# Will this change to a Trainium2 kernel pass its check?

The kernel runs 3 model parts in a row (fastc, vitl, phimoe) on the 8 cores of one Trainium2 chip. It is written with Tile and Bass and kept as a source tree under src/, which a build step joins into one file. The check builds it, runs it in the instruction-level simulator with the race detector on, and compares the outputs with a reference. The source before the change passes.

## The change

~~~diff
--- a/src/common/exchange.py
+++ b/src/common/exchange.py
@@ -1,5 +1,6 @@
 from contextlib import contextmanager
 from concourse import mybir
+from concourse.replica_groups import get_cc_xor_peer_info
 from src.common.engines import whole
 from src.common.names import EVERYONE
 class Opened:
@@ -10,10 +11,25 @@
             sem = next(self.sems)
             inc = self.cc.remote_dma_broadcast_einops(out, src, remote_sem=sem, sizes=sizes, exact_deps=True, **{kind: pattern})
             self.cc.wait_inc(sem, inc, acquire=[out])
+    def gather(self, m, out, src):
+        sem = next(self.sems)
+        for arm in m.tc.SwitchCoreId([mybir.EngineType.Pool], n=128):
+            chip, rank = arm.logical // 8 * 8, arm.logical % 8
+            peers = [get_cc_xor_peer_info(chip + r, r) for r in range(1, 8)]
+            if rank:
+                to = peers[rank - 1]
+                self.cc.remote_dma(out[:, rank, :], src, remote_sem=sem, pid=to.peer_pid, routing_id=to.peer_routing_id, dma_engine_mask=to.peer_dma_mask)
+            else:
+                self.cc.wait_entry_barrier(synchronizes=[out])
+                self.cc.wait_inc(sem, sum(p.peer_dma_mask.bit_count() for p in peers), acquire=[out])
 @contextmanager
 def opened(m, outs, sends, stream=None):
     with m.tc.collective(replica_groups=EVERYONE, shared_outs=outs, sems=sends, stream=stream) as cc:
         yield Opened(cc)
+def on_core_0(m, engine):
+    for arm in m.tc.SwitchCoreId([engine], n=128):
+        if arm.logical % 8 == 0:
+            yield
 def aside(m, behind, *moves):
     with opened(m, [out for out, *_ in moves], len(moves), "aside") as cc:
         if behind:
--- a/src/common/memory.py
+++ b/src/common/memory.py
@@ -87,6 +87,7 @@
     "ph_tiles16": (211520, "keys", "keys"),
     "ph_rot": (211648, "keys", "pattend"),
     "ph_avg": (14912, "keys", "pattend"),
+    "ph_ones": (15168, "keys", "pattend"),
     "vl_mixT": (22528, "project", "project"),
     "vl_xb": (31744, "project", "leave"),
     "vl_n_stats": (37888, "project", "project"),
@@ -107,8 +108,8 @@
     "ph_xT": (45312, "pattend", "pattend"),
     "ph_c": (45568, "pattend", "pattend"),
     "ph_sq": (46080, "pattend", "pattend"),
-    "ph_var": (46336, "pattend", "pattend"),
-    "ph_root": (46400, "pattend", "pattend"),
+    "ph_diag": (46336, "pattend", "pattend"),
+    "ph_root": (46400, "keys", "pattend"),
     "ph_cn": (46464, "pattend", "pattend"),
     "ph_scaled": (46976, "pattend", "pattend"),
     "ph_hT": (48000, "pattend", "pattend"),
--- a/src/common/names.py
+++ b/src/common/names.py
@@ -4,5 +4,6 @@
 ACT = mybir.ActivationFunctionType
 ALU = mybir.AluOpType
 AXIS_X = mybir.AxisListType.X
+SP = mybir.EngineType.SP
 EVERYONE = [list(range(8))]
 
--- a/src/phimoe/attend.py
+++ b/src/phimoe/attend.py
@@ -18,8 +18,7 @@
     s_new = dve.did(nc.vector.tensor_tensor(h.s_new[:, :], ps, h.mask[:, :], ALU.add))
     dve.wait(pe.did(last))
     sT = dve.did(nc.vector.tensor_copy(out=h.sT[:, :, :], in_=by_key.rearrange("p t h b -> p t (h b)")))
-    own.up(32 - own.t)
-    m.act.did(nc.scalar.activation(out=h.stats[:, 7:8], in_=m.const.half[0:64, 0:1], func=ACT.Exp))
+    own.down(2)
     pe.wait(sT)
     for t in range(2):
         last = nc.tensor.transpose(m.arena.bank(6)[0:64, 256 + t * 128 : 384 + t * 128], h.sT[:, t, :], h.ident32[:, :])
@@ -61,16 +60,14 @@
     with section(m, "ph_attend") as done:
         own.begin(done)
         qk, v_new = qkv(m, h, own, rows(m, h, own))
-        own.up(1)
         Pn = softmax(m, h, *scores(m, h, own, qk, v_new))
-        own.down(12)
+        own.down(9)
         made = mix(m, h, own, Pn, v_new)
-        done.at(m.pe.now(), m.const.ident, h.shares, h.avg, h.xT, h.sq, h.hT, h.wq, h.wk, h.wv, h.rot, h.raw, h.qk, h.keys, h.sT, h.ident32,
+        done.at(m.pe.now(), m.const.ident, h.shares, h.avg, h.ones, h.diag, h.xT, h.sq, h.hT, h.wq, h.wk, h.wv, h.rot, h.raw, h.qk, h.keys, h.sT, h.ident32,
                 h.Pn, h.vT, h.v_new, h.PT, h.PT_new, h.values, m.arena.pairs[3])
-        done.at(made, h.xT, h.c, h.sq, h.res, h.var, h.root, h.cn, h.cols.cols, h.scaled, h.hT, h.raw, h.qk, h.sT, h.s_new, h.mask, h.stats,
+        done.at(made, h.xT, h.c, h.sq, h.res, h.root, h.diag, h.ident32, h.cn, h.cols.cols, h.scaled, h.hT, h.raw, h.qk, h.sT, h.s_new, h.mask, h.stats,
                 h.P, h.Pn, h.PT, h.PT_new, h.mix, m.arena.pairs[3])
         done.act = [h.vT, h.v_new, h.P, h.s_new, h.stats, m.const.half, m.arena.pairs[3]]
-        done.pool = [h.var, h.root, m.const.half]
-        own.down(2)
+        done.pool = [h.root, m.const.half]
         own.end()
 
--- a/src/phimoe/leave.py
+++ b/src/phimoe/leave.py
@@ -8,7 +8,7 @@
         own.begin(done)
         for j in range(2):
             nc.tensor.matmul(ps[:, 128 * j : 128 * j + 128], lhsT=h.res[:, j, :], rhs=m.const.ident[:, :], start=j == 0, stop=False)
-        own.down(48 - 32 * own.piece + 16 - own.k)
+        own.down(20)
         by_half = h.mix_all[:, :, :].rearrange("p (v a) (h b) -> p a v h b", a=2, b=OWN)
         for a, (line, copy) in enumerate(((m.dve, nc.vector.tensor_copy), (act, nc.scalar.copy))):
             out = h.mixT[:, :, :].rearrange("p (v h) (a b) -> p a v h b", v=4, a=2)[:, a]
@@ -22,9 +22,10 @@
         act.did(nc.scalar.copy(out=h.y2[:, :], in_=ps))
         done.at(ready, h.res, h.mixT, h.wo, m.const.ident, m.arena.pairs[3])
         done.act = [h.y2, m.arena.pairs[3]]
+        own.down(12)
         own.end()
 def mix_to_all(h):
     return to_all(h.mix_all[:, :, :], h.mix[:, :], "R p f -> S p R f")
-def y2_to_all(h):
-    return to_all(h.y2_all[:, :].rearrange("p (r f) -> p r f", f=256), h.y2[:, :], "R p f -> S p R f")
+def y2_of_all(h):
+    return h.y2_all[:, :].rearrange("p (r f) -> p r f", f=256)
 
--- a/src/phimoe/prepare.py
+++ b/src/phimoe/prepare.py
@@ -7,7 +7,9 @@
         g, r = nc.vector, h.cols.n - 2
         cos, sin = h.cols.cols[:, r : r + 1], h.cols.cols[:, r + 1 : r + 2]
         pool.did(nc.gpsimd.tensor_copy(out=h.ident32[:, :], in_=c.ident[:, :]))
-        pool.did(nc.gpsimd.memset(h.avg[:, :], 1 / 1024))
+        for t, value in ((h.avg, 1 / 1024), (h.root, 1.0)):
+            pool.did(nc.gpsimd.memset(t[:, :], value))
+        dve.did(g.memset(h.ones[:, :], 1.0))
         for j in range(4):
             self.tiles = dve.did(g.tensor_copy(out=h.tiles16[:, j, :], in_=c.ident[0:OWN, 0:OWN]))
         dve.wait(h.cols.turn(m, 5))
@@ -33,6 +35,6 @@
         constants.mask(m, h)
         done.pe = [h.keys, h.cols.rows, h.tiles16, m.const.ident, *m.arena.pairs[0:3]]
         done.act = [h.keys, m.arena.pairs[0], m.arena.pairs[1]]
-        done.dve = [h.cols.cols, h.mask, h.rot, h.tiles16, h.keys, m.const.ident, m.const.minus, m.arena.pairs[1], m.arena.pairs[2]]
-        done.pool = [h.ident32, h.avg, m.const.ident]
+        done.dve = [h.ones, h.cols.cols, h.mask, h.rot, h.tiles16, h.keys, m.const.ident, m.const.minus, m.arena.pairs[1], m.arena.pairs[2]]
+        done.pool = [h.ident32, h.avg, h.root, m.const.ident]
 
--- a/src/phimoe/qkv.py
+++ b/src/phimoe/qkv.py
@@ -1,3 +1,4 @@
+from src.common.names import ACT
 from src.phimoe.config import OWN
 def qkv(m, h, own, ready):
     nc, pe, act, dve = m.nc, m.pe, m.act, m.dve
@@ -9,6 +10,8 @@
         ps = raw_ps[:, j * OWN : (j + 1) * OWN] if j < 5 else v_ps
         for k in range(16):
             t = nc.tensor.matmul(ps, lhsT=w[:, k, c : c + 128], rhs=hT[:, k, :], start=k == 0, stop=k == 15)
+        if j == 3:
+            own.up(2)
         if j > 3:
             ready.append(pe.did(t))
     dve.wait(ready[0])
@@ -23,5 +26,8 @@
     pv = m.arena.bank16(7)[0:OWN, 128:256]
     pe.wait(vT)
     act.wait(pe.did(nc.tensor.transpose(pv, h.vT[:, :], m.const.ident[:, :])))
-    return qk, act.did(nc.scalar.copy(out=h.v_new[:, :], in_=pv))
+    v_new = act.did(nc.scalar.copy(out=h.v_new[:, :], in_=pv))
+    own.up(32 - own.t)
+    act.did(nc.scalar.activation(out=h.stats[:, 7:8], in_=m.const.half[0:64, 0:1], func=ACT.Exp))
+    return qk, v_new
 
--- a/src/phimoe/rows.py
+++ b/src/phimoe/rows.py
@@ -13,28 +13,32 @@
     dve.wait(pe.did(last))
     t = dve.did(nc.vector.tensor_copy(out=h.xT[:, :, :], in_=y1[:, :, m.ds(half * OWN, OWN)]))
     own.up(1)
-    def mean(c, x, tick):
-        out = m.arena.bank(7)[:, c : c + OWN]
-        pe.wait(tick)
-        for k in range(8):
-            last = nc.tensor.matmul(out, lhsT=h.avg[:, :], rhs=x[:, k, :], start=k == 0, stop=k == 7)
-        return out, pe.did(last)
+    mean = m.arena.bank(7)[:, 0:OWN]
+    pe.wait(t)
+    for k in range(8):
+        last = nc.tensor.matmul(mean, lhsT=h.avg[:, :], rhs=h.xT[:, k, :], start=k == 0, stop=k == 7)
+    dve.wait(pe.did(last))
     by_row = lambda x: x.unsqueeze(1).to_broadcast(one)
-    out, t = mean(0, h.xT, t)
-    dve.wait(t)
-    centered = dve.did(nc.vector.tensor_tensor(h.c[:, :, :], h.xT[:, :, :], by_row(out), ALU.subtract))
-    dve.wait(centered)
+    dve.wait(dve.did(nc.vector.tensor_tensor(h.c[:, :, :], h.xT[:, :, :], by_row(mean), ALU.subtract)))
     squares = dve.did(nc.vector.tensor_tensor(h.sq[:, :, :], h.c[:, :, :], h.c[:, :, :], ALU.mult))
     dve.did(nc.vector.tensor_copy(out=h.res[:, :, :], in_=y1[:, m.ds((m.pid_dve & 3) * 2, 2), :]))
     own.up(2)
-    out, t = mean(OWN, h.sq, squares)
-    dve.wait(t)
-    pool.wait(dve.did(nc.vector.tensor_scalar(h.var[:, :], out, EPS, None, ALU.add)))
-    dve.wait(pool.did(nc.gpsimd.tensor_tensor(h.root[:, :], h.var[:, :], m.const.half[:, 0:1].to_broadcast([128, OWN]), ALU.pow)))
-    dve.wait(dve.did(nc.vector.tensor_tensor(h.cn[:, :, :], h.c[:, :, :], by_row(h.root[:, :]), ALU.mult)))
+    var = m.arena.bank(7)[0:OWN, 32:33]
+    pe.wait(squares)
+    for k in range(8):
+        last = nc.tensor.matmul(var, lhsT=h.sq[:, k, :], rhs=h.avg[:, 0:1], start=k == 0, stop=k == 7)
+    dve.wait(pe.did(last))
+    pool.wait(dve.did(nc.vector.tensor_scalar(h.root[0:OWN, 0:1], var, EPS, None, ALU.add)))
+    dve.wait(pool.did(nc.gpsimd.tensor_tensor(h.root[:, 1:2], h.root[:, 0:1], m.const.half[:, 0:1], ALU.pow)))
+    diag = dve.did(nc.vector.tensor_scalar(h.diag[:, :], h.ident32[0:OWN, 0:OWN], h.root[0:OWN, 1:2], None, ALU.mult))
+    own.up(3)
+    roots = m.arena.bank(7)[:, 64 : 64 + OWN]
+    pe.wait(diag)
+    dve.wait(pe.did(nc.tensor.matmul(roots, lhsT=h.ones[:, :], rhs=h.diag[:, :], start=True, stop=True)))
+    dve.wait(dve.did(nc.vector.tensor_tensor(h.cn[:, :, :], h.c[:, :, :], by_row(roots), ALU.mult)))
     gain, bias = (h.cols.cols[:, 16 * j : 16 * j + 16].rearrange("p (c k) -> p c k", c=2).unsqueeze(3).to_broadcast(wide) for j in range(2))
     dve.wait(dve.did(nc.vector.tensor_tensor(h.scaled[:, :, :, :], h.cn[:, :, :].unsqueeze(1).to_broadcast(wide), gain, ALU.mult)))
     t = dve.did(nc.vector.tensor_tensor(h.hT[:, :, :, :], h.scaled[:, :, :, :], bias, ALU.add))
-    own.up(4)
+    own.up(3)
     return t
 
--- a/src/phimoe/state.py
+++ b/src/phimoe/state.py
@@ -25,8 +25,9 @@
         self.xT = at("ph_xT", [128, 8, OWN], BF16)
         self.c = at("ph_c", [128, 8, OWN], F32)
         self.sq = at("ph_sq", [128, 8, OWN], BF16)
-        self.var = at("ph_var", [128, OWN], F32)
-        self.root = at("ph_root", [128, OWN], F32)
+        self.root = at("ph_root", [128, 2], F32)
+        self.diag = at("ph_diag", [OWN, OWN], F32)
+        self.ones = at("ph_ones", [OWN, 128], F32)
         self.cn = at("ph_cn", [128, 8, OWN], F32)
         self.res = at("ph_res", [128, 2, ROWS], BF16)
         self.scaled = at("ph_scaled", [128, 2, 8, OWN], F32)
--- a/src/schedule.py
+++ b/src/schedule.py
@@ -1,6 +1,5 @@
-from src.common.engines import section
-from src.common.exchange import aside, in_written_order, opened
-from src.common.names import BF16
+from src.common.exchange import aside, in_written_order, on_core_0, opened
+from src.common.names import BF16, SP
 from src.common.stream import Stream
 from src.fastc import attend as fc_attend
 from src.fastc.conv import conv
@@ -11,7 +10,7 @@
 from src.fastc.start import Meanwhile, load_small, start
 from src.fastc.state import Fastc
 from src.phimoe import attend as ph_attend
-from src.phimoe.leave import leave, mix_to_all, y2_to_all
+from src.phimoe.leave import leave, mix_to_all, y2_of_all
 from src.phimoe.prepare import prepare
 from src.phimoe.rows import shares_to_all
 from src.phimoe.state import Phimoe
@@ -20,8 +19,7 @@
 from src.vitl.enter import enter
 from src.vitl.fold import Fold, fold_bias_now
 from src.vitl.last import last_mlp
-from src.vitl.mlp import Own
-from src.vitl.mlp import to_rows as y1_to_rows
+from src.vitl.mlp import Own, rest
 from src.vitl.project import last_to_all, project, turn_bias
 from src.vitl.state import Vitl
 def fastc(m, f, v, h, stream):
@@ -68,30 +66,34 @@
     with opened(m, [h.shares[:, :, :]], 1) as cc:
         last_mlp(m, v, h, own)
         cc.send(shares_to_all(h))
-    stream.start(16, behind=(h.last_got,))
-    stream.start(17, 15, behind=(h.shares,))
+    stream.start(16, 17, 15, behind=(h.shares,))
     return own
 def phimoe(m, v, h, own):
+    store = m.nc.sync.dma_start
+    rows = m.outs[1][:, :].rearrange("(r p) f -> p r f", p=128)
+    def y1_out(i):
+        cols = slice(PIECES[i][0], PIECES[i][0] + PIECES[i][1])
+        store(out=rows[:, 0, cols], in_=v.y1[i][:, :])
+        store(out=rows[:, 1:8, cols], in_=h.y1_all[i][:, 1:8, :])
     with opened(m, [h.mix_all[:, :, :]], 1) as cc:
         ph_attend.attend(m, h, own)
         cc.send(mix_to_all(h))
+    with opened(m, [h.y1_all[0][:, :, :]], 1, "aside") as cc:
+        rest(m, v, own, 32 - own.k)
+        cc.gather(m, h.y1_all[0][:, :, :], v.y1[0][:, :])
     with opened(m, [h.y2_all[:, :]], 1) as cc:
         leave(m, h, own)
-        cc.send(y2_to_all(h))
-    rows = m.outs[1][:, :].rearrange("(r p) f -> p r f", p=128)
-    out = lambda i, first, width: m.nc.sync.dma_start(out=rows[:, :, first : first + width], in_=h.y1_all[i][:, :, :])
-    aside(m, (), y1_to_rows(v, h, 0))
-    aside(m, (), y1_to_rows(v, h, 1))
-    with opened(m, [h.y1_all[2][:, :, :]], 1, "aside") as cc:
-        with section(m, "vl_rest") as done:
-            own.begin(done)
-            own.down(32 - own.k)
-            own.end()
-        cc.send(y1_to_rows(v, h, 2))
-    out(0, *PIECES[0][0:2])
-    m.nc.sync.dma_start(out=m.outs[2][:, :], in_=h.y2_all[:, :])
-    for i in (1, 2):
-        out(i, *PIECES[i][0:2])
+        cc.gather(m, y2_of_all(h), h.y2[:, :])
+    with opened(m, [h.y1_all[i][:, :, :] for i in (1, 2)], 2, "aside") as cc:
+        cc.gather(m, h.y1_all[1][:, :, :], v.y1[1][:, :])
+        rest(m, v, own, 32)
+        cc.gather(m, h.y1_all[2][:, :, :], v.y1[2][:, :])
+    for _ in on_core_0(m, SP):
+        y1_out(0)
+        store(out=m.outs[2][:, 0:256], in_=h.y2[:, :])
+        store(out=m.outs[2][:, 256:2048], in_=h.y2_all[:, 256:2048])
+        y1_out(1)
+        y1_out(2)
 def run(m):
     y0_all = m.nc.dram_tensor("y0_all", [1280, 512], BF16)
     stream = Stream(m)
--- a/src/vitl/mlp.py
+++ b/src/vitl/mlp.py
@@ -1,5 +1,4 @@
-from src.common.engines import Banks
-from src.common.exchange import to_all
+from src.common.engines import Banks, section
 from src.common.names import ACT, ALU
 from src.common.norms import in_turn
 from src.vitl.config import PIECES, SLOPE
@@ -45,6 +44,9 @@
                 made = m.dve.did(nc.vector.scalar_tensor_tensor(y1[:, :], ps, 1 / SLOPE, v.xb[:, first : first + width], ALU.mult, ALU.add))
                 self.use(made, y1, v.xb, pair)
                 self.piece += 1
-def to_rows(v, h, i):
-    return to_all(h.y1_all[i][:, :, :], v.y1[i][:, :], "R p f -> S p R f")
+def rest(m, v, own, n):
+    with section(m, "vl_rest") as done:
+        own.begin(done)
+        own.down(n)
+        own.end()
 
~~~

## Review

The diff moves ph_root to live from keys, adds ph_ones at 15168 and replaces ph_var by ph_diag in src/common/memory.py. What offsets and lifetimes do the ph_, vl_ and fc_ entries of that table have around those bytes?

~~~text
$ grep -rnE '"[a-z0-9]+_[A-Za-z0-9_]+": \((4[0-9]{4}|3[0-9]{4}|1[0-9]{4}|[0-9]{1,4}),|PHASES|ORDER' src/common/memory.py
12:    "fc_early_rows": (2048, "start", "ffn1"),
13:    "fc_taps_rows": (3072, "start", "ffn1"),
14:    "fc_rows": (2432, "start", "heads"),
15:    "fc_bias_rows": (4096, "start", "ffn2"),
16:    "fc_angles": (9216, "start", "ffn1"),
17:    "fc_mix_got": (16000, "start", "conv"),
18:    "fc_n_stats": (18048, "start", "out"),
19:    "fc_n_mv": (18112, "start", "out"),
20:    "fc_n_rstd": (18144, "start", "out"),
21:    "fc_n_xn0": (18176, "start", "out"),
22:    "fc_n_xn1": (19200, "start", "out"),
23:    "fc_mask": (32704, "start", "conv"),
24:    "fc_xin": (32768, "start", "ffn1"),
27:    "fc_early_cols": (2304, "ffn1", "ffn1"),
28:    "fc_cols": (2688, "ffn1", "ffn2"),
29:    "fc_taps_cols": (3328, "ffn1", "ffn1"),
30:    "fc_trig": (8192, "ffn1", "ffn1"),
31:    "fc_x": (9856, "ffn1", "out"),
34:    "fc_trigT": (30784, "ffn1", "heads"),
35:    "fc_rot": (31424, "ffn1", "heads"),
36:    "fc_hid": (34816, "ffn1", "ffn1", "ffn2", "ffn2"),
37:    "fc_wqk": (40960, "ffn1", "heads"),
41:    "fc_raw": (32768, "heads", "heads"),
42:    "fc_straight": (35328, "heads", "heads"),
43:    "fc_turned": (36608, "heads", "heads"),
44:    "fc_qk": (49152, "heads", "attend"),
47:    "fc_mix_send": (13952, "attend", "conv"),
48:    "fc_PT0": (32768, "attend", "attend"),
49:    "fc_PT1": (36224, "attend", "attend"),
52:    "fc_bc_g_out": (6144, "conv", "out"),
53:    "fc_bc_b_out": (7168, "conv", "out"),
54:    "fc_gate": (32768, "conv", "conv"),
55:    "fc_u": (35456, "conv", "conv"),
62:    "vl_V": (13952, "ffn2", "vattend"),
64:    "fc_y00": (40960, "ffn2", "vattend"),
65:    "vl_qT": (43008, "ffn2", "vattend"),
66:    "vl_kT": (47104, "ffn2", "vattend"),
70:    "fc_cT0": (16064, "out", "enter"),
71:    "fc_cT1": (16704, "out", "enter"),
72:    "fc_y01": (41984, "out", "vattend"),
(88 lines in all)
~~~

The grep answered only for part of the table: vl_V at 13952 lives ffn2 to vattend, and the output was cut before the ph_ entries. What do the entries from line 58 on say of the tiles beside 14912, 15168, 46336 and 46400 during keys?

~~~text
$ cat -n src/common/memory.py | sed -n '58,137p'
58	    "vl_rows": (208896, "conv", "ffn2"),
59	    "vl_bv": (209984, "conv", "out"),
60	    "ph_rows": (210496, "conv", "keys"),
61	    "ph_flag": (209440, "conv", "mlp"),
62	    "vl_V": (13952, "ffn2", "vattend"),
63	    "vl_b_o": (25600, "ffn2", "project"),
64	    "fc_y00": (40960, "ffn2", "vattend"),
65	    "vl_qT": (43008, "ffn2", "vattend"),
66	    "vl_kT": (47104, "ffn2", "vattend"),
67	    "vl_cols": (209152, "ffn2", "project"),
68	    "vl_ba16": (209920, "ffn2", "out"),
69	    "vl_bv2": (210240, "ffn2", "enter"),
70	    "fc_cT0": (16064, "out", "enter"),
71	    "fc_cT1": (16704, "out", "enter"),
72	    "fc_y01": (41984, "out", "vattend"),
73	    "vl_bias": (209952, "out", "enter"),
74	    "vl_c": (2048, "enter", "enter"),
75	    "vl_rinv": (209536, "enter", "vattend"),
76	    "vl_up2": (12288, "enter", "enter"),
77	    "vl_b_up": (12544, "enter", "mlp"),
78	    "vl_PT0": (2048, "vattend", "vattend"),
79	    "vl_PT1": (6144, "vattend", "vattend"),
80	    "vl_mix_send": (18432, "vattend", "project"),
81	    "vl_mix_got": (20480, "vattend", "mlp"),
82	    "vl_xr": (24576, "vattend", "project"),
83	    "vl_b_down": (35840, "vattend", "project"),
84	    "ph_cols": (210752, "keys", "pattend"),
85	    "ident32": (210944, "keys", "pattend"),
86	    "ph_mask": (211456, "keys", "pattend"),
87	    "ph_tiles16": (211520, "keys", "keys"),
88	    "ph_rot": (211648, "keys", "pattend"),
89	    "ph_avg": (14912, "keys", "pattend"),
90	    "vl_mixT": (22528, "project", "project"),
91	    "vl_xb": (31744, "project", "leave"),
92	    "vl_n_stats": (37888, "project", "project"),
93	    "vl_n_mv": (37952, "project", "project"),
94	    "vl_n_rstd": (37984, "project", "project"),
95	    "vl_n_xn0": (38016, "project", "project"),
96	    "vl_hT": (40096, "project", "pattend"),
97	    "ph_last_send": (43008, "project", "mlp"),
98	    "ph_last_got": (51200, "project", "mlp"),
99	    "vl_hid0": (2048, "mlp", "leave"),
100	    "vl_hid1": (4096, "mlp", "leave"),
101	    "vl_hid2": (6144, "mlp", "leave"),
102	    "vl_hid3": (8192, "mlp", "leave"),
103	    "ph_last_x": (43520, "mlp", "mlp"),
104	    "ph_last_hid": (44544, "mlp", "mlp"),
105	    "ph_share": (44800, "mlp", "pattend"),
106	    "ph_shares": (55296, "mlp", "pattend"),
107	    "ph_xT": (45312, "pattend", "pattend"),
108	    "ph_c": (45568, "pattend", "pattend"),
109	    "ph_sq": (46080, "pattend", "pattend"),
110	    "ph_var": (46336, "pattend", "pattend"),
111	    "ph_root": (46400, "pattend", "pattend"),
112	    "ph_cn": (46464, "pattend", "pattend"),
113	    "ph_scaled": (46976, "pattend", "pattend"),
114	    "ph_hT": (48000, "pattend", "pattend"),
115	    "ph_res": (48512, "pattend", "leave"),
116	    "ph_raw": (48640, "pattend", "pattend"),
117	    "ph_qk": (48800, "pattend", "pattend"),
118	    "ph_vT": (48960, "pattend", "pattend"),
119	    "ph_v_new": (48992, "pattend", "pattend"),
120	    "ph_sT": (49248, "pattend", "pattend"),
121	    "ph_s_new": (49760, "pattend", "pattend"),
122	    "ph_P": (49824, "pattend", "pattend"),
123	    "ph_Pn": (12288, "pattend", "pattend"),
124	    "ph_PT": (12832, "pattend", "pattend"),
125	    "ph_PT_new": (13088, "pattend", "pattend"),
126	    "ph_stats": (13216, "pattend", "pattend"),
127	    "ph_mix": (13248, "pattend", "leave"),
128	    "ph_mix_all": (59392, "pattend", "leave"),
129	    "vl_y10": (10240, "leave", "leave"),
130	    "vl_y11": (11264, "leave", "leave"),
131	    "vl_y12": (11776, "leave", "leave"),
132	    "ph_mixT": (13376, "leave", "leave"),
133	    "ph_y2": (14400, "leave", "leave"),
134	    "ph_y2_all": (51200, "leave", "leave"),
135	}
136	def verify(sizes):
137	    index = STAGES.index
~~~

Lines 65 and 89 show vl_qT starting at 43008 until vattend and ph_avg at 14912; the section order was not shown. With ph_root resized and ph_diag and ph_ones added in src/phimoe/state.py by the diff, what shapes and memory do y1_all and y2_all have there?

~~~text
$ cat -n src/phimoe/state.py | sed -n '1,70p'
1	from src.common.columns import Columns
2	from src.common.names import BF16, F32
3	from src.common.memory import FIXED_AT, RING_AT, SLOT
4	from src.phimoe.config import OWN, ROWS
5	from src.vitl.config import PIECES
6	class Phimoe:
7	    def __init__(self, m, stream):
8	        at, i = m.arena.at, m.ins
9	        self.cols = Columns(m, "ph", [(k, i["phimoe_" + k]) for k in ("g_a", "b_a")], spare=2)
10	        self.ident32 = at("ident32", [128, 128], F32)
11	        self.mask = at("ph_mask", [64, OWN], F32)
12	        self.tiles16 = at("ph_tiles16", [OWN, 4, OWN], BF16)
13	        self.rot = at("ph_rot", [128, 128], BF16)
14	        self.keys, self.values = (m.arena.on("ph_" + n, [128, OWN, 2, 128], BF16, FIXED_AT + b) for n, b in (("keys", 0), ("values", 8192)))
15	        self.flag = at("ph_flag", [128, 1], F32)
16	        self.avg = at("ph_avg", [128, 128], BF16)
17	        self.last_send = at("ph_last_send", [128, 8, ROWS], BF16)
18	        self.last_got = at("ph_last_got", [128, 8, 8 * ROWS], BF16)
19	        self.last_hid = at("ph_last_hid", [128, 4, ROWS], BF16)
20	        self.last_x = at("ph_last_x", [128, 8 * ROWS], F32)
21	        self.share = at("ph_share", [128, 8 * ROWS], BF16)
22	        self.shares = at("ph_shares", [128, 8, 8 * ROWS], BF16)
23	        self.y1_all = [m.arena.on(f"ph_y1_all{i}", [128, 8, width], BF16, RING_AT + 2 * SLOT + 16 * first)
24	                       for i, (first, width, _) in enumerate(PIECES)]
25	        self.xT = at("ph_xT", [128, 8, OWN], BF16)
26	        self.c = at("ph_c", [128, 8, OWN], F32)
27	        self.sq = at("ph_sq", [128, 8, OWN], BF16)
28	        self.var = at("ph_var", [128, OWN], F32)
29	        self.root = at("ph_root", [128, OWN], F32)
30	        self.cn = at("ph_cn", [128, 8, OWN], F32)
31	        self.res = at("ph_res", [128, 2, ROWS], BF16)
32	        self.scaled = at("ph_scaled", [128, 2, 8, OWN], F32)
33	        self.hT = at("ph_hT", [128, 2, 8, OWN], BF16)
34	        self.raw = at("ph_raw", [128, 5, OWN], BF16)
35	        self.qk = at("ph_qk", [128, 5, OWN], BF16)
36	        self.vT = at("ph_vT", [128, OWN], BF16)
37	        self.v_new = at("ph_v_new", [OWN, 128], BF16)
38	        self.sT = at("ph_sT", [128, 2, 64], F32)
39	        self.s_new = at("ph_s_new", [64, OWN], F32)
40	        self.P = at("ph_P", [64, 272], F32)
41	        self.Pn = at("ph_Pn", [64, 272], BF16)
42	        self.PT = at("ph_PT", [128, 2, 64], BF16)
43	        self.PT_new = at("ph_PT_new", [OWN, 64], BF16)
44	        self.stats = at("ph_stats", [64, 8], F32)
45	        self.mix = at("ph_mix", [128, 64], BF16)
46	        self.mix_all = at("ph_mix_all", [128, 8, 64], BF16)
47	        self.mixT = at("ph_mixT", [128, 16, ROWS], BF16)
48	        self.y2 = at("ph_y2", [ROWS, 256], BF16)
49	        self.y2_all = at("ph_y2_all", [ROWS, 2048], BF16)
50	        self.wq = stream.add("ph_wq", 16, 0, i["phimoe_w_q"])
51	        self.wk, self.wv, self.wo = (stream.add("ph_w" + c, 17, b, i["phimoe_w_" + c]) for c, b in (("k", 0), ("v", 4096), ("o", 8192)))
52	    def load(self, m, done):
53	        q, i = m.nc.sync, m.ins
54	        for t, k in ((self.keys, "phimoe_k_past"), (self.values, "phimoe_v_past")):
55	            sem = m.tc.alloc_semaphore("in_" + k)
56	            for b in range(0, OWN, 8):
57	                q.dma_start(out=t[:, b : b + 8, :, :], in_=i[k][b : b + 8, 0, :, :].rearrange("b (t p) e -> p b t e", p=128)).then_inc(sem, 16)
58	            done.more[(sem, 32)] = [t]
59	        table, in_flag = m.nc.inline_tensor(m.np.array([[r == 7] for r in range(8)], dtype="float32"), name="ph_last_core"), m.tc.alloc_semaphore("in_flag")
60	        q.dma_start(out=self.flag[:, :], in_=table[m.ds(m.pid, 1), :].to_broadcast([128, 1])).then_inc(in_flag, 16)
61	        done.more[(in_flag, 16)] = [self.flag]
62	        r = self.cols.n - 2
63	        self.cols.load(m, done, q, [(self.cols.rows[r + j : r + j + 1, c : c + 64], i[k]) for j, k in enumerate(("phimoe_cos", "phimoe_sin")) for c in (0, 64)])
~~~

Hazards to settle: byte overlap of ph_root, ph_ones and ph_diag; reads of root after the memset; weight-stream counts; the gather semaphore. What does src/phimoe/rows.py say of OWN, m.const.half and the waits?

~~~text
$ cat -n src/phimoe/rows.py | sed -n '1,45p'
1	from src.common.exchange import to_all
2	from src.common.names import ALU
3	from src.phimoe.config import EPS, OWN, ROWS
4	def shares_to_all(h):
5	    return to_all(h.shares[:, :, :], h.share[:, :], "R p f -> S p R f")
6	def rows(m, h, own):
7	    nc, pe, dve, pool = m.nc, m.pe, m.dve, m.pool
8	    half, wide, one = m.pid_dve & 1, [128, 2, 8, OWN], [128, 8, OWN]
9	    y1 = m.arena.bank(6)[:, 0:256]
10	    for r in range(8):
11	        last = nc.tensor.matmul(y1, lhsT=m.const.ident[:, :], rhs=h.shares[:, r, :], start=r == 0, stop=r == 7)
12	    y1 = y1.rearrange("p (k t) -> p k t", t=ROWS)
13	    dve.wait(pe.did(last))
14	    t = dve.did(nc.vector.tensor_copy(out=h.xT[:, :, :], in_=y1[:, :, m.ds(half * OWN, OWN)]))
15	    own.up(1)
16	    def mean(c, x, tick):
17	        out = m.arena.bank(7)[:, c : c + OWN]
18	        pe.wait(tick)
19	        for k in range(8):
20	            last = nc.tensor.matmul(out, lhsT=h.avg[:, :], rhs=x[:, k, :], start=k == 0, stop=k == 7)
21	        return out, pe.did(last)
22	    by_row = lambda x: x.unsqueeze(1).to_broadcast(one)
23	    out, t = mean(0, h.xT, t)
24	    dve.wait(t)
25	    centered = dve.did(nc.vector.tensor_tensor(h.c[:, :, :], h.xT[:, :, :], by_row(out), ALU.subtract))
26	    dve.wait(centered)
27	    squares = dve.did(nc.vector.tensor_tensor(h.sq[:, :, :], h.c[:, :, :], h.c[:, :, :], ALU.mult))
28	    dve.did(nc.vector.tensor_copy(out=h.res[:, :, :], in_=y1[:, m.ds((m.pid_dve & 3) * 2, 2), :]))
29	    own.up(2)
30	    out, t = mean(OWN, h.sq, squares)
31	    dve.wait(t)
32	    pool.wait(dve.did(nc.vector.tensor_scalar(h.var[:, :], out, EPS, None, ALU.add)))
33	    dve.wait(pool.did(nc.gpsimd.tensor_tensor(h.root[:, :], h.var[:, :], m.const.half[:, 0:1].to_broadcast([128, OWN]), ALU.pow)))
34	    dve.wait(dve.did(nc.vector.tensor_tensor(h.cn[:, :, :], h.c[:, :, :], by_row(h.root[:, :]), ALU.mult)))
35	    gain, bias = (h.cols.cols[:, 16 * j : 16 * j + 16].rearrange("p (c k) -> p c k", c=2).unsqueeze(3).to_broadcast(wide) for j in range(2))
36	    dve.wait(dve.did(nc.vector.tensor_tensor(h.scaled[:, :, :, :], h.cn[:, :, :].unsqueeze(1).to_broadcast(wide), gain, ALU.mult)))
37	    t = dve.did(nc.vector.tensor_tensor(h.hT[:, :, :, :], h.scaled[:, :, :, :], bias, ALU.add))
38	    own.up(4)
39	    return t
~~~

The state file gives y1_all in the weight ring from RING_AT + 2 * SLOT; rows.py lines 30 to 34 order the root through dve and pool. With gather now ahead of leave, where does src/common/stream.py place the slot that holds ph_wo, and what waits guard its reuse?

~~~text
$ cat -n src/common/stream.py | sed -n '1,75p'
1	from src.common.engines import section, whole
2	from src.common.memory import RING, RING_AT, SLOT
3	from src.common.names import BF16
4	def hold(m, tensors):
5	    if tensors:
6	        m.nc.sync.keepalive_nop([m.nc.sync.lower_ap(whole(t)) for t in tensors])
7	class Stream:
8	    def __init__(self, m):
9	        self.m, self.loads = m, {}
10	    def add(self, name, slot, inner, src):
11	        t = self.place(name, slot, inner, src.shape[0] // 128, src.shape[1])
12	        self.load(name, slot, t, [(t[:, :, :], src.rearrange("(k p) n -> p k n", p=128))])
13	        return t
14	    def place(self, name, slot, inner, k, n):
15	        return self.m.arena.on(name, [128, k, n], BF16, RING_AT + (slot % RING) * SLOT + inner)
16	    def load(self, name, slot, tensor, moves):
17	        self.loads.setdefault(slot, []).append((name, tensor, moves))
18	    def start(self, *slots, behind=()):
19	        with section(self.m, "load") as done:
20	            hold(self.m, behind)
21	            self.emit(done, *slots)
22	            next(iter(done.more.values())).extend(behind)
23	    def emit(self, done, *slots):
24	        for s in slots:
25	            for name, tensor, moves in self.loads.pop(s):
26	                sem = self.m.tc.alloc_semaphore("in_" + name)
27	                for out, src in moves:
28	                    self.m.nc.sync.dma_start(out=out, in_=src).then_inc(sem, 16)
29	                done.more[(sem, 16 * len(moves))] = [tensor]
~~~

A second side of the same hazard is the order in which pieces are issued. What does src/vitl/mlp.py, named in the diff, say of own.t, own.k, own.up, own.down, own.end, the weights each reads and the piece counts?

~~~text
$ cat -n src/vitl/mlp.py | sed -n '1,52p'
1	from src.common.engines import Banks
2	from src.common.exchange import to_all
3	from src.common.names import ACT, ALU
4	from src.common.norms import in_turn
5	from src.vitl.config import PIECES, SLOPE
6	class Own:
7	    def __init__(self, m, v):
8	        self.m, self.v, self.t, self.piece, self.k = m, v, 0, 0, 0
9	    def begin(self, done):
10	        self.done, self.banks, self.made, self.used = done, Banks(self.m, (0, 1, 2, 3)), {}, {}
11	    def end(self):
12	        for tick, tensor in self.used.values():
13	            self.done.at(tick, tensor)
14	    def use(self, tick, *tensors):
15	        for t in tensors:
16	            self.used[tick[0], id(t)] = tick, t
17	    def up(self, n):
18	        m, v, nc = self.m, self.v, self.m.nc
19	        for t in range(self.t, self.t + n):
20	            b, w = self.banks.take(), v.up[t // 8]
21	            ps = m.arena.bank(b)[:, 0:128]
22	            for i, k in enumerate(in_turn(8)):
23	                last = nc.tensor.matmul(ps, lhsT=w[:, k, t % 8 * 128 : t % 8 * 128 + 128], rhs=v.hT[:, k, :], start=i == 0, stop=i == 7)
24	            ready = m.pe.did(last)
25	            m.act.wait(ready)
26	            self.made[t] = m.act.did(nc.scalar.activation(out=v.hid[t // 8][:, t % 8, :], in_=ps, func=ACT.Silu, scale=SLOPE, bias=v.b_up[:, t : t + 1]))
27	            self.banks.give(b, self.made[t])
28	            self.use(ready, w, v.hT, m.arena.pairs[b // 2])
29	            self.use(self.made[t], v.hid[t // 8], v.b_up, m.arena.pairs[b // 2])
30	        self.t += n
31	    def down(self, n):
32	        m, v, nc = self.m, self.v, self.m.nc
33	        for i in range(n):
34	            (first, width, b), k = PIECES[self.piece], self.k
35	            ps, pair = m.arena.bank(b)[:, 0:width], m.arena.pairs[b // 2]
36	            m.pe.wait(self.made.get(k), None if k else self.banks.free.get(b))
37	            last = nc.tensor.matmul(ps, lhsT=v.hid[k // 8][:, k % 8, :], rhs=v.down[k // 8][:, k % 8, first : first + width], start=k == 0, stop=k == 31)
38	            self.k = (k + 1) % 32
39	            if k % 8 == 7 or i == n - 1:
40	                ready = m.pe.did(last)
41	                self.use(ready, v.hid[k // 8], v.down[k // 8], pair)
42	            if k == 31:
43	                m.dve.wait(ready)
44	                y1 = v.y1[self.piece]
45	                made = m.dve.did(nc.vector.scalar_tensor_tensor(y1[:, :], ps, 1 / SLOPE, v.xb[:, first : first + width], ALU.mult, ALU.add))
46	                self.use(made, y1, v.xb, pair)
47	                self.piece += 1
48	def to_rows(v, h, i):
49	    return to_all(h.y1_all[i][:, :, :], v.y1[i][:, :], "R p f -> S p R f")
~~~

The diff joins the stream.start calls for 16, 17 and 15 into one, in the same order, and drops h.last_got as a thing to stay behind. What do the lines of src/schedule.py say of the slot order, the collectives and the calls before phimoe?

~~~text
$ cat -n src/schedule.py | sed -n '26,105p'
26	from src.vitl.state import Vitl
27	def fastc(m, f, v, h, stream):
28	    start(m, f, stream)
29	    ffn(m, f, f.xin, "f1", f.f1up, f.f1down, Meanwhile(m, f), then_norm(m, f, EPS), 3)
30	    with opened(m, [f.qT[0:64, :], f.kT[0:64, :]], 2) as cc:
31	        queries_keys(m, f)
32	        cc.send(*to_heads(f))
33	    with opened(m, [f.V[:, :, 0:64]], 3, "values") as cc:
34	        values(m, f)
35	        cc.send(*values_to_heads(f))
36	    stream.start(4, 5, 6, behind=(f.kT, f.V))
37	    with opened(m, [f.mix_got[0:84, :, :]], 1) as cc:
38	        fc_attend.attend(m, f)
39	        cc.send(fc_attend.to_owners(f))
40	    load_small(m, f, v, h)
41	    stream.start(7, 8, 9, behind=(f.mix_got,))
42	    with opened(m, [c[:, :, :, :] for c in v.c_all], 2) as cc:
43	        conv(m, f)
44	        stream.start(10, 11)
45	        ffn(m, f, f.x, "f2", f.f2up, f.f2down, Fold(m, v), then_out(m, f), 5, now=(0,))
46	        turn_out(m, f, 0)
47	        cc.send(to_next(f, v, 0))
48	        second_group(m, f)
49	        fold_bias_now(m, v)
50	        turn_out(m, f, 1)
51	        cc.send(to_next(f, v, 1))
52	def vitl(m, f, v, h, stream, y0_all):
53	    turn_bias(m, v)
54	    enter(m, v)
55	    stream.start(12, 13, behind=v.c_all)
56	    aside(m, (), *to_rows(f, y0_all))
57	    stream.start(14)
58	    v.load_late(m, y0_all)
59	    with opened(m, [v.mix_got[:, :, :]], 1) as cc:
60	        vl_attend.attend(m, v)
61	        cc.send(vl_attend.to_owners(v))
62	    m.nc.sync.dma_start(out=m.outs[0][:, :], in_=y0_all[:, :])
63	    prepare(m, h)
64	    own = Own(m, v)
65	    with opened(m, [h.last_got[:, :, :]], 1) as cc:
66	        project(m, v, h)
67	        cc.send(last_to_all(h))
68	    with opened(m, [h.shares[:, :, :]], 1) as cc:
69	        last_mlp(m, v, h, own)
70	        cc.send(shares_to_all(h))
71	    stream.start(16, behind=(h.last_got,))
72	    stream.start(17, 15, behind=(h.shares,))
73	    return own
74	def phimoe(m, v, h, own):
75	    with opened(m, [h.mix_all[:, :, :]], 1) as cc:
76	        ph_attend.attend(m, h, own)
77	        cc.send(mix_to_all(h))
78	    with opened(m, [h.y2_all[:, :]], 1) as cc:
79	        leave(m, h, own)
80	        cc.send(y2_to_all(h))
81	    rows = m.outs[1][:, :].rearrange("(r p) f -> p r f", p=128)
82	    out = lambda i, first, width: m.nc.sync.dma_start(out=rows[:, :, first : first + width], in_=h.y1_all[i][:, :, :])
83	    aside(m, (), y1_to_rows(v, h, 0))
84	    aside(m, (), y1_to_rows(v, h, 1))
85	    with opened(m, [h.y1_all[2][:, :, :]], 1, "aside") as cc:
86	        with section(m, "vl_rest") as done:
87	            own.begin(done)
88	            own.down(32 - own.k)
89	            own.end()
90	        cc.send(y1_to_rows(v, h, 2))
91	    out(0, *PIECES[0][0:2])
92	    m.nc.sync.dma_start(out=m.outs[2][:, :], in_=h.y2_all[:, :])
93	    for i in (1, 2):
94	        out(i, *PIECES[i][0:2])
95	def run(m):
96	    y0_all = m.nc.dram_tensor("y0_all", [1280, 512], BF16)
97	    stream = Stream(m)
98	    f, v, h = Fastc(m, stream), Vitl(m, stream), Phimoe(m, stream)
99	    m.arena.check()
100	    with in_written_order(m):
101	        fastc(m, f, v, h, stream)
102	        phimoe(m, v, h, vitl(m, f, v, h, stream, y0_all))
~~~

Stream lines 14 to 15 place a weight at slot modulo RING; schedule.py puts leave after the new first gather. Open hazards: y1_all[0] over ph_wo or down weights, the entry barrier, the gather count and order, engine waits. What are RING, SLOT, the first stages, PIECES and each slot number?

~~~text
$ grep -rnE '^(RING|RING_AT|SLOT|FIXED_AT|STAGES|PIECES|OWN|ROWS|SLOPE)\b|^ +\"start\", |stream\.(add|place|load)\(|"(vl_up|vl_down|ph_w)|place\(|bank(16)?\([0-9]\)|own\.(up|down)\(' src
src/vitl/config.py:3:OWN = 128
src/vitl/config.py:5:SLOPE = 1.702
src/vitl/config.py:6:PIECES = ((0, 512, 4), (512, 256, 0), (768, 256, 2))
src/vitl/last.py:10:        own.up(8)
src/vitl/last.py:11:        ps = [m.arena.bank(6)[:, ROWS * j : ROWS * j + ROWS] for j in range(4)]
src/vitl/last.py:19:        x = m.arena.bank(7)[:, 0:256]
src/vitl/last.py:24:        own.up(1)
src/vitl/last.py:26:        share = m.arena.bank(6)[:, 128:384]
src/vitl/last.py:35:        own.up(9)
src/vitl/state.py:34:        self.raw, self.folded = (stream.place(n, 6, b, k, 384) for n, b, k in (("vl_raw", 0, 8), ("vl_folded", 6144, 4)))
src/vitl/state.py:36:        stream.load("vl_raw", 6, self.raw, [(self.raw[:, :, 128 * j : 128 * j + 128], i["vitl_w_" + k].rearrange("(k p) n -> p k n", p=128))
src/vitl/state.py:38:        self.wo = stream.add("vl_wo", 7, 0, i["vitl_w_o"])
src/vitl/state.py:40:        self.up, self.down = ([stream.place(f"vl_{n}{j}", s + j, 0, 8, 1024) for j in range(4)] for n, s in (("up", 8), ("down", 12)))
src/vitl/state.py:43:            stream.load(f"vl_up{j}", 8 + j, self.up[j], [(self.up[j][:, :, 512 * a : 512 * a + 512], up[:, :, m.ds(first[a] * 512, 512)]) for a in range(2)])
src/vitl/state.py:44:            stream.load(f"vl_down{j}", 12 + j, self.down[j], [(self.down[j][:, 4 * a : 4 * a + 4, :], down[:, m.ds(first[a] * 4, 4), :]) for a in range(2)])
src/vitl/state.py:45:        self.up2 = at("vl_up2", [128, 2, 32], F32)
src/vitl/fold.py:39:    ps = m.arena.bank(2)
src/vitl/fold.py:46:    ps = m.arena.bank(3)[0:1, 0:128]
src/vitl/enter.py:31:        emit([m.arena.bank(4)[:, 0:64], m.arena.bank(5)[:, 0:64]], 1, 1, 16, lambda t: t[:, 0:64].rearrange("p (r t) -> p r t", r=1))
src/schedule.py:88:            own.down(32 - own.k)
src/common/warm.py:7:    m.pe.did(idle_matmul(m, m.arena.bank(0)))
src/common/stream.py:11:        t = self.place(name, slot, inner, src.shape[0] // 128, src.shape[1])
src/common/stream.py:14:    def place(self, name, slot, inner, k, n):
src/common/memory.py:1:STAGES = ("start", "ffn1", "heads", "attend", "conv", "ffn2", "out",
src/common/memory.py:5:RING_AT, SLOT, RING = 61_440, 16_384, 8
src/common/memory.py:6:FIXED_AT = RING_AT + RING * SLOT
src/common/memory.py:76:    "vl_up2": (12288, "enter", "enter"),
src/common/attention.py:12:        for c in order.replace(" ", ""):
src/common/attention.py:21:            idle_matmul(self.m, self.m.arena.bank(7))
src/common/attention.py:59:        ps = self.m.arena.bank(7)
src/phimoe/config.py:1:ROWS, WIDTH = 32, 2048
src/phimoe/config.py:2:OWN = 16
src/phimoe/rows.py:9:    y1 = m.arena.bank(6)[:, 0:256]
src/phimoe/rows.py:15:    own.up(1)
src/phimoe/rows.py:17:        out = m.arena.bank(7)[:, c : c + OWN]
src/phimoe/rows.py:29:    own.up(2)
src/phimoe/rows.py:38:    own.up(4)
src/phimoe/state.py:50:        self.wq = stream.add("ph_wq", 16, 0, i["phimoe_w_q"])
src/phimoe/state.py:51:        self.wk, self.wv, self.wo = (stream.add("ph_w" + c, 17, b, i["phimoe_w_" + c]) for c, b in (("k", 0), ("v", 4096), ("o", 8192)))
src/phimoe/leave.py:6:    ps = m.arena.bank(6)[0:ROWS, 0:256]
(68 lines in all)
~~~

The lines gave RING 8, slots 8 to 11 for vl_up and 12 to 15 for vl_down, so y1_all in ring place 2 covers vl_up2 and no ph weight (17 modulo 8 is 1). Where do the libraries define remote_dma, wait_entry_barrier, wait_inc and get_cc_xor_peer_info?

~~~text
$ grep -rnE 'def (remote_dma|wait_entry_barrier|wait_inc|get_cc_xor_peer_info|remote_dma_broadcast\w*|collective|SwitchCoreId|_?entry_barrier\w*)\b|get_cc_xor_peer_info|wait_entry_barrier|peer_dma_mask' lib/concourse
(library or docs, not printed)
~~~

The matches showed get_cc_xor_peer_info at lib/concourse/replica_groups.py 551 and the entry barrier in kernels/custom_comms/tree_scatter.py 376, but not how remote_dma waits for it. Do the docs say whether each sender waits for the receiving core before remote_dma?

~~~text
$ grep -rnE 'entry.barrier|def remote_dma\(|synchronizes' docs
(library or docs, not printed)
~~~

Does the code around tree_scatter.py 376, which calls wait_entry_barrier, send with remote_dma on other cores under the same kind of arms?

~~~text
$ cat -n lib/concourse/kernels/custom_comms/tree_scatter.py | sed -n '325,400p'
(library or docs, not printed)
~~~

The docs lines name the entry barrier of tc.collective as one of the handshakes to order a remote DMA into a peer after, where its replica group holds that peer, and tree_scatter lines 375 to 376 call wait_entry_barrier on arms without sends; how remote_dma itself waits was not shown. Piece 0 accumulates in bank 4, and down(2) now starts it inside scores. Which banks do scores, softmax and mix use, and which ticks do they wait for?

~~~text
$ cat -n src/phimoe/attend.py | sed -n '1,76p'
1	from src.common.engines import section
2	from src.common.names import ACT, ALU, AXIS_X
3	from src.phimoe.config import OWN, SCALE
4	from src.phimoe.qkv import qkv
5	from src.phimoe.rows import rows
6	def scores(m, h, own, qk, v_new):
7	    nc, pe, dve = m.nc, m.pe, m.dve
8	    q = h.qk[:, 0:4, :]
9	    pe.wait(qk)
10	    ps = m.arena.bank(6)[0:64, 128 : 128 + OWN]
11	    new = pe.did(nc.tensor.matmul(ps, lhsT=q.rearrange("p h b -> p (h b)"), rhs=h.qk[:, 4, :], start=True, stop=True))
12	    pe.wait(v_new)
13	    by_key = m.arena.bank(7)[:, 128:256].rearrange("p (t h b) -> p t h b", t=2, b=OWN)
14	    for b in range(OWN):
15	        for t in range(2):
16	            last = nc.tensor.matmul(by_key[:, t, :, b], lhsT=h.keys[:, b, t, :], rhs=q[:, :, b], start=True, stop=True)
17	    dve.wait(new)
18	    s_new = dve.did(nc.vector.tensor_tensor(h.s_new[:, :], ps, h.mask[:, :], ALU.add))
19	    dve.wait(pe.did(last))
20	    sT = dve.did(nc.vector.tensor_copy(out=h.sT[:, :, :], in_=by_key.rearrange("p t h b -> p t (h b)")))
21	    own.up(32 - own.t)
22	    m.act.did(nc.scalar.activation(out=h.stats[:, 7:8], in_=m.const.half[0:64, 0:1], func=ACT.Exp))
23	    pe.wait(sT)
24	    for t in range(2):
25	        last = nc.tensor.transpose(m.arena.bank(6)[0:64, 256 + t * 128 : 384 + t * 128], h.sT[:, t, :], h.ident32[:, :])
26	    return pe.did(last), s_new
27	def softmax(m, h, rows, s_new):
28	    nc, act, dve, st = m.nc, m.act, m.dve, h.stats
29	    past = m.arena.bank(6)[0:64, 256:512]
30	    dve.wait(s_new)
31	    dve.did(nc.vector.tensor_reduce(out=st[:, 1:2], in_=h.s_new[:, :], axis=AXIS_X, op=ALU.max))
32	    dve.wait(rows)
33	    dve.wait(dve.did(nc.vector.tensor_reduce(out=st[:, 0:1], in_=past, axis=AXIS_X, op=ALU.max)))
34	    act.wait(dve.did(nc.vector.tensor_scalar(st[:, 2:3], st[:, 0:1], st[:, 1:2], -SCALE, ALU.max, ALU.mult)))
35	    act.did(nc.scalar.activation(out=h.P[:, 0:256], in_=past, func=ACT.Exp, scale=SCALE, bias=st[:, 2:3], accum_out=st[:, 3:4]))
36	    t = act.did(nc.scalar.activation(out=h.P[:, 256:272], in_=h.s_new[:, :], func=ACT.Exp, scale=SCALE, bias=st[:, 2:3], accum_out=st[:, 4:5]))
37	    dve.wait(t)
38	    dve.wait(dve.did(nc.vector.tensor_tensor(st[:, 5:6], st[:, 3:4], st[:, 4:5], ALU.add)))
39	    dve.wait(dve.did(nc.vector.reciprocal(st[:, 6:7], st[:, 5:6])))
40	    return dve.did(nc.vector.tensor_scalar(h.Pn[:, :], h.P[:, :], st[:, 6:7], None, ALU.mult))
41	def mix(m, h, own, Pn, v_new):
42	    nc, pe, act, dve = m.nc, m.pe, m.act, m.dve
43	    ps = m.arena.bank16(7)[:, 512:704]
44	    pe.wait(Pn, v_new)
45	    for t in range(2):
46	        nc.tensor.transpose(ps[:, t * 64 : t * 64 + 64], h.Pn[:, t * 128 : t * 128 + 128], m.const.ident[0:64, 0:64])
47	    dve.wait(pe.did(nc.tensor.transpose(ps[0:OWN, 128:192], h.Pn[:, 256:272], m.const.ident[0:64, 0:64])))
48	    dve.did(nc.vector.tensor_copy(out=h.PT_new[:, :], in_=ps[0:OWN, 128:192]))
49	    t = dve.did(nc.vector.tensor_copy(out=h.PT[:, :, :].rearrange("p t c -> p (t c)"), in_=ps[:, 0:128]))
50	    own.down(2)
51	    out = m.arena.bank(6)[:, 0:64]
52	    cols, weights = out.rearrange("p (h b) -> p h b", b=OWN), h.PT[:, :, :].rearrange("p t (h b) -> p t h b", b=OWN)
53	    pe.wait(v_new, t)
54	    nc.tensor.matmul(out, lhsT=h.v_new[:, :], rhs=h.PT_new[:, :], start=True, stop=False)
55	    for b in range(OWN):
56	        for t in range(2):
57	            last = nc.tensor.matmul(cols[:, :, b], lhsT=h.values[:, b, t, :], rhs=weights[:, t, :, b], start=False, stop=b == OWN - 1 and t == 1)
58	    dve.wait(pe.did(last))
59	    return dve.did(nc.vector.tensor_copy(out=h.mix[:, :], in_=out))
60	def attend(m, h, own):
61	    with section(m, "ph_attend") as done:
62	        own.begin(done)
63	        qk, v_new = qkv(m, h, own, rows(m, h, own))
64	        own.up(1)
65	        Pn = softmax(m, h, *scores(m, h, own, qk, v_new))
66	        own.down(12)
67	        made = mix(m, h, own, Pn, v_new)
68	        done.at(m.pe.now(), m.const.ident, h.shares, h.avg, h.xT, h.sq, h.hT, h.wq, h.wk, h.wv, h.rot, h.raw, h.qk, h.keys, h.sT, h.ident32,
69	                h.Pn, h.vT, h.v_new, h.PT, h.PT_new, h.values, m.arena.pairs[3])
70	        done.at(made, h.xT, h.c, h.sq, h.res, h.var, h.root, h.cn, h.cols.cols, h.scaled, h.hT, h.raw, h.qk, h.sT, h.s_new, h.mask, h.stats,
71	                h.P, h.Pn, h.PT, h.PT_new, h.mix, m.arena.pairs[3])
72	        done.act = [h.vT, h.v_new, h.P, h.s_new, h.stats, m.const.half, m.arena.pairs[3]]
73	        done.pool = [h.var, h.root, m.const.half]
74	        own.down(2)
75	        own.end()
~~~

Left open: the internals of section, the wait inside remote_dma, the increment per DMA engine, and whether outputs of cores other than core 0 are compared. Does the changed kernel pass with these?

## Verdict

1. The change computes the variance per row and spreads its root by a matmul, moves up/down pieces, and gathers y1 and y2 on core 0, which alone stores them.
2. Bytes: ph_avg ends at 15168, where the 512 bytes of ph_ones start. ph_diag takes 46336 to 46400, ph_root 46400 to 46408, ph_cn starts at 46464. ph_root now lives from keys; vl_qT and vl_V end at vattend (memory.py 62, 65). The memset fills the partitions that pow reads beyond OWN.
3. Chain: pe, dve and pool wait for each other's tick at each step of the new root; the diff lists ones, diag, root and ident32 in done.
4. Counts: up gives 32. down gives 2 + 9 + 2 = 13, then 32 - 13, then 20 + 12, then 32, so each gather follows its piece. Piece 0 uses bank 4; attend.py uses 6 and 7.
5. Ring: y1_all lies in place 2, over vl_up2 (slot 10), while ph_wo is slot 17, place 1. vl_up2 is last read by the up calls of ph_attend; the collective with shared_outs follows.
6. Weighing most: remote writes and the count. The awaited sum uses the senders' own masks. tree_scatter.py 373 to 400 likewise has wait_entry_barrier, wait_inc and remote_dma under SwitchCoreId arms. The wait inside remote_dma, the section internals and the comparison of other cores' outputs stay open; they likely hold.

Forecast: passes.

## The check

~~~text
tile_stack_fastc_vitl_phimoe.py: 39 modules, 1840 lines
Relative error of output 0 in the simulator: 3.694e-03
Relative error of output 1 in the simulator: 4.542e-03
Relative error of output 2 in the simulator: 5.673e-03
1 passed
~~~

## What the pass rests on

The check passed, with relative errors of 3.694e-03, 4.542e-03 and 5.673e-03, but its output did not say which wait carries the result. The rebuilt root crosses from pool to dve inside one section, where the ticks order the steps. Does the run fail once the dve wait on the pow tick is gone?

In src/phimoe/rows.py the dve wait on the pool tick of the pow guards h.root[:, 1:2]. The next dve instruction reads h.root[0:16, 1:2] to build h.diag. Both lie in section ph_attend, and no other wait in the printed lines stands between the pow and that read. Without it dve depends on nothing that pool does after the variance is written, so it may read the 1.0 of the memset while gpsimd still writes the root. The race detector should report a write by Pool and a read by DVE on ph_root.

~~~diff
--- a/src/phimoe/rows.py
+++ b/src/phimoe/rows.py
@@ -29,7 +29,7 @@
         last = nc.tensor.matmul(var, lhsT=h.sq[:, k, :], rhs=h.avg[:, 0:1], start=k == 0, stop=k == 7)
     dve.wait(pe.did(last))
     pool.wait(dve.did(nc.vector.tensor_scalar(h.root[0:OWN, 0:1], var, EPS, None, ALU.add)))
-    dve.wait(pool.did(nc.gpsimd.tensor_tensor(h.root[:, 1:2], h.root[:, 0:1], m.const.half[:, 0:1], ALU.pow)))
+    pool.did(nc.gpsimd.tensor_tensor(h.root[:, 1:2], h.root[:, 0:1], m.const.half[:, 0:1], ALU.pow))
     diag = dve.did(nc.vector.tensor_scalar(h.diag[:, :], h.ident32[0:OWN, 0:OWN], h.root[0:OWN, 1:2], None, ALU.mult))
     own.up(3)
     roots = m.arena.bank(7)[:, 64 : 64 + OWN]
~~~

Likely a data race: the build should succeed, then the simulator's race detector should raise RaceCondition on ph_root between the gpsimd pow that writes column 1 and the vector tensor_scalar that reads it.

~~~text
tile_stack_fastc_vitl_phimoe.py: 39 modules, 1840 lines
E   concourse.bass_interp.WorkerRaceCondition: Worker process crashed during simulation: 1 (exit code 1), 2 (exit code 1), 3 (exit code 1), 4 (exit code 1), 5 (exit code 1), 6 (exit code 1), 7 (exit code 1), 8 (exit code 1)
E   Worker 1 raised bass_rust.RaceCondition: Single-core race (core 0)
E   READ(timed_kernel/ph_root_236) without proper synchronization with prior op WRITE(timed_kernel/ph_root_236) which is Pool instruction #50, but this READ is only synchronized with Pool instructions through #49.
E   Prior Instruction I-3383 :  PL TensorTensor wait:S[did_pool]>=44 out=[dt.float32@timed_kernel/ph_root_236_set+1:[[2, 128], [1, 1]]] in=[dt.float32@timed_kernel/ph_root_236_set:[[2, 128], [1, 1]], dt.float32@timed_kernel/half_97_set:[[8, 128], [1, 1]]] op=AluOpType.pow  update:S[did_pool]++1 layer=timed_kernel
E   Current Instruction I-3384 : DVE TensorScalarPtr out=[dt.float32@timed_kernel/ph_diag_237_set:[[16, 16], [1, 16]]] in=[dt.float32@timed_kernel/ident32_216_set:[[128, 16], [1, 16]], dt.float32@timed_kernel/ph_root_236_set+1:[[2, 16], [1, 1]]] op0=AluOpType.mult reverse0=False op1=AluOpType.bypass reverse1=False apply_transpose=False is_tensor_scalar_addr=False is_scalar_tensor_tensor=False is_tensor_tensor_scan=False negate_second_output=False  update:S[did_dve]++1 layer=timed_kernel
E   Prior WRITE AP: PhysicalAccessPattern(ap=[[2, 128], [1, 1]], offset=1, dtype=dt.float32, dynamic_ap_info=None, memref='timed_kernel/ph_root_236', memsetref='timed_kernel/ph_root_236_set', shape_register=None, bass_ap=None)
E   Current READ AP: PhysicalAccessPattern(ap=[[2, 16], [1, 1]], offset=1, dtype=dt.float32, dynamic_ap_info=None, memref='timed_kernel/ph_root_236', memsetref='timed_kernel/ph_root_236_set', shape_register=None, bass_ap=None)
E   Shadow view of prior WRITE:1785
E   Shadow view of current READ:1787
E   Prior Instruction Traceback:
E     File "test_sim_stack_fastc_vitl_phimoe.py", line 1161, in test_tile_stack_fastc_vitl_phimoe
E       _rtest()
E     File "test_sim_stack_fastc_vitl_phimoe.py", line 867, in test_tile_stack_fastc_vitl_phimoe
E       _ret = tile_stack_fastc_vitl_phimoe_kernel(tc, ins, outs)
E     File "src/main.py:12, in tile_stack_fastc_vitl_phimoe_kernel
E       schedule__run(common_machine__Machine(tc, ins, outs))
E     File "src/schedule.py:104, in schedule__run
E       schedule__phimoe(m, v, h, schedule__vitl(m, f, v, h, stream, y0_all))
E     File "src/schedule.py:79, in schedule__phimoe
E       phimoe_attend__attend(m, h, own)
E     File "src/phimoe/attend.py:62, in phimoe_attend__attend
E       qk, v_new = phimoe_qkv__qkv(m, h, own, phimoe_rows__rows(m, h, own))
E     File "src/phimoe/rows.py:32, in phimoe_rows__rows
E       pool.did(nc.gpsimd.tensor_tensor(h.root[:, 1:2], h.root[:, 0:1], m.const.half[:, 0:1], common_names__ALU.pow))
E   Current Instruction Traceback:
E     File "test_sim_stack_fastc_vitl_phimoe.py", line 1161, in test_tile_stack_fastc_vitl_phimoe
E       _rtest()
E     File "test_sim_stack_fastc_vitl_phimoe.py", line 867, in test_tile_stack_fastc_vitl_phimoe
E       _ret = tile_stack_fastc_vitl_phimoe_kernel(tc, ins, outs)
E     File "src/main.py:12, in tile_stack_fastc_vitl_phimoe_kernel
E       schedule__run(common_machine__Machine(tc, ins, outs))
E     File "src/schedule.py:104, in schedule__run
E       schedule__phimoe(m, v, h, schedule__vitl(m, f, v, h, stream, y0_all))
E     File "src/schedule.py:79, in schedule__phimoe
E       phimoe_attend__attend(m, h, own)
E     File "src/phimoe/attend.py:62, in phimoe_attend__attend
E       qk, v_new = phimoe_qkv__qkv(m, h, own, phimoe_rows__rows(m, h, own))
E     File "src/phimoe/rows.py:33, in phimoe_rows__rows
E       diag = dve.did(nc.vector.tensor_scalar(h.diag[:, :], h.ident32[0:phimoe_config__OWN, 0:phimoe_config__OWN], h.root[0:phimoe_config__OWN, 1:2], None, common_names__ALU.mult))
E   caused by RuntimeError: in instruction I-3384: OpDebugInfo(OpDebugInfoData { op_name: None, tensorizer_id: None, filename: Some("tile_stack_fastc_vitl_phimoe.py"), lineno: Some(1062), bass_funcname: Some("phimoe_rows__rows"), kernel_name: Some("test_tile_stack_fastc_vitl_phimoe:timed_kernel"), 
E   (The other workers' errors are in this exception's `raised`, and on stderr.)
1 failed
~~~

## Why

In src/phimoe/rows.py the gpsimd pow writes column 1 of h.root, and the next vector instruction reads it to build h.diag. The changed kernel passed with dve waiting for the pow's pool tick between the two. With that wait alone removed, the race detector raised RaceCondition on ph_root: the read was synchronized with Pool instructions through #49, and the write was #50. This shows that the wait orders this pair, not that it suffices for the pass. The runs do not isolate the gathers on core 0, y1_all over vl_up2, the moved up and down pieces or the memset of h.root.

In these runs, the vector engine's read of a root that gpsimd had written in section ph_attend held with a dve wait on the pow's tick and raced without it.

Read before the verdict: src/common/memory.py:58-137, src/phimoe/state.py:1-70, src/phimoe/rows.py:1-45, src/common/stream.py:1-75, src/vitl/mlp.py:1-52, src/schedule.py:26-105, lib/concourse/kernels/custom_comms/tree_scatter.py:325-400, src/phimoe/attend.py:1-76.
